# Will this change to a Trainium2 kernel pass its check?

The kernel runs 3 model parts in a row (beit, qwen317, starcoder3) on the 8 cores of one Trainium2 chip. It is written with Tile and Bass and kept as a source tree under src/, which a build step joins into one file. The check builds it, runs it in the instruction-level simulator with the race detector on, and compares the outputs with a reference. The source before the change passes.

## The change

~~~diff
--- a/src/beit/tail.py
+++ b/src/beit/tail.py
@@ -10,14 +10,15 @@
     nc, s = k.nc.tensor, k.sem
     nc.wait_ge(s[f"d_in{min(a, EARLY)}"], LAND[a] if a < EARLY else LAND[TILES - 1])
     if a == 2:
-        nc.wait_ge(s["d_ea"], TILES)
-    if a > 2:
-        nc.wait_ge(s["t_a"], a)
+        nc.wait_ge(s["d_ed"], 4)
+        nc.wait_ge(s["d_ea"], 4)
+    if a == 4:
+        nc.wait_ge(s["t_a"], 4)
     for j in range(FT):
         mm = nc.matmul(bank(k, a)[:, j * 16 : (j + 1) * 16], k.sb("b_recv")[:, a, j * 128 : (j + 1) * 128], k.sb("pick")[:, 0:16], start=True, stop=True)
     mm.then_inc(s["t_p"], 1)
 def bank(k, a):
-    return k.bank((0, 1, 3, 4, 5)[a])
+    return k.bank((0, 1, 6, 7, 5)[a])
 def reduce_dve(k, a):
     nc, s, tmp = k.nc.vector, k.sem, k.sb("b_ytmp")[:, a % 2, :, :]
     nc.wait_ge(s["t_p"], SUM[a])
--- a/src/qwen/attn.py
+++ b/src/qwen/attn.py
@@ -14,8 +14,7 @@
 def scores_pe(k, a):
     nc, s, qkT = k.nc.tensor, k.sem, k.sb("q_qkT")
     nc.wait_ge(s["q_td"], 2 * a + 1)
-    if a:
-        nc.wait_ge(s["q_ex"], 2 * a)
+    nc.wait_ge(*((s["q_ex"], 2) if a else (s["d_ea"], 5)))
     for g in range(2):
         ps = k.bank(3)[:, g * 256 : g * 256 + 128 * (a + 1)]
         if a:
@@ -28,7 +27,7 @@
     nc, s = k.nc.tensor, k.sem
     nc.wait_ge(s["q_nd"], 3 * a + 3)
     if a:
-        nc.wait_ge(s["q_pe"], a)
+        nc.wait_ge(s["x_ed"], 1)
     for g in range(2):
         for c in range(a + 1):
             at = (g * (a + 1) + c) * 128
@@ -39,7 +38,7 @@
     nc.wait_ge(s["q_pe"], a + 1)
     nc.wait_ge(s["q_v"], a + 1)
     if a:
-        nc.wait_ge(s["q_me"], a)
+        nc.wait_ge(s["x_ea"], 1)
     for g in range(2):
         for c in range(a + 1):
             mm = nc.matmul(k.bank(5)[:, g * 128 : (g + 1) * 128], k.sb("q_v")[:, c, :], k.sb("q_pT")[:, a, g * (a + 1) + c, :], start=c == 0, stop=c == a)
@@ -78,8 +77,8 @@
     nc, s, n = k.nc.vector, k.sem, 2 * (a + 1)
     nc.wait_ge(s["q_pt"], a + 1)
     nc.tensor_copy(k.sb("q_pT")[:, a, 0:n, :], k.bank_bf(4)[:, 0 : n * 128].rearrange("p (n t) -> p n t", n=n)).then_inc(s["q_pe"], 1)
-def mix_act(k, a):
-    nc, s = k.nc.scalar, k.sem
+def mix_dve(k, a):
+    nc, s = k.nc.vector, k.sem
     nc.wait_ge(s["q_mm"], a + 1)
-    nc.activation(k.sb("q_mixT")[:, a, :, :], k.bank(5)[:, 0:256].rearrange("p (g t) -> p g t", g=2), ACT.Copy).then_inc(s["q_me"], 1)
+    nc.tensor_copy(k.sb("q_mixT")[:, a, :, :], k.bank(5)[:, 0:256].rearrange("p (g t) -> p g t", g=2)).then_inc(s["q_me"], 1)
 
--- a/src/qwen/load.py
+++ b/src/qwen/load.py
@@ -1,24 +1,27 @@
 from src.beit.load import END as BEIT_END, rows
 from src.common.kit import MUL
-WQKV = BEIT_END
-WO = WQKV + 3
-WGU = WO + 1
-WDOWN = WGU + 6
+WQ = BEIT_END
+WGU = WQ + 1
+WGU2 = WGU + 3
+WO = WGU2 + 1
+WKV = WO + 1
+WGU3 = WKV + 2
+WDOWN = WGU3 + 2
 END = WDOWN + 6
+GATE_UP = (WGU, WGU + 1, WGU + 2, WGU2, WGU3, WGU3 + 1)
 SEMS = ("q_small_in",)
 def loads(k):
     mixed, normed, handed = (("a_in", 80),), (("h_in3", 16),), (("y_in1", 16), ("ss_in1", 16))
-    gate_up = (mixed, normed, normed, handed, handed, handed)
-    out = []
-    for name, lo, n in (("q", 0, 256), ("k", 256, 128), ("v", 384, 128)):
-        out.append((k.sb("q_wqkv")[:, :, lo : lo + n], rows(k, f"qwen317_w_{name}"), None))
-    out.append((k.sb("q_wo")[:], rows(k, "qwen317_w_o"), mixed))
-    for c in range(3):
-        for n, name in enumerate(("gate", "up")):
-            out.append((k.sb("q_wgu")[:, c, n, :, :], rows(k, f"qwen317_w_{name}")[:, :, c * 256 : (c + 1) * 256], gate_up[2 * c + n]))
+    def projection(name, lo, n, credits):
+        return k.sb("q_wqkv")[:, :, lo : lo + n], rows(k, f"qwen317_w_{name}"), credits
+    def gate_up(c, n, credits):
+        return k.sb("q_wgu")[:, c, n, :, :], rows(k, f"qwen317_w_{('gate', 'up')[n]}")[:, :, c * 256 : (c + 1) * 256], credits
+    out = [projection("q", 0, 256, None), gate_up(0, 0, None), gate_up(0, 1, None), gate_up(1, 0, None), gate_up(1, 1, mixed),
+           (k.sb("q_wo")[:], rows(k, "qwen317_w_o"), mixed), projection("k", 256, 128, mixed), projection("v", 384, 128, mixed),
+           gate_up(2, 0, normed), gate_up(2, 1, normed)]
     down = rows(k, "qwen317_w_down")
-    out += [(k.sb("q_wdown")[:, m, :], down[:, m, :], handed) for m in range(6)]
-    assert len(out) == END - WQKV
+    out += [(k.sb("q_wdown")[:, m, :], down[:, m, :], handed if m else normed) for m in range(6)]
+    assert len(out) == END - WQ
     return out
 def small_sp(k):
     s = k.sem["q_small_in"]
@@ -28,7 +31,7 @@
         k.nc.sync.dma_start(out=k.sb("q_gn")[:, n, :], in_=k.ins[f"qwen317_g_{name}"][:].partition_broadcast(128)).then_inc(s, 16)
 def tables_pool(k):
     nc, cs, gn, tab = k.nc.gpsimd, k.sb("q_cs"), k.sb("q_gn"), k.sb("q_tab")
-    nc.wait_ge(k.sem["o_p"], 4)
+    nc.wait_ge(k.sem["o_d"], 13)
     nc.wait_ge(k.sem["q_small_in"], 64)
     for t in range(4):
         half = slice(0, 64) if t in (0, 3) else slice(64, 128)
--- a/src/qwen/mlp.py
+++ b/src/qwen/mlp.py
@@ -9,8 +9,8 @@
 def up_pe(k, u):
     nc, s, a, c = k.nc.tensor, k.sem, u // CHUNKS, u % CHUNKS
     if a == 0:
-        stream.landed(k, nc, load.WGU + 2 * c)
-        stream.landed(k, nc, load.WGU + 2 * c + 1)
+        stream.landed(k, nc, load.GATE_UP[2 * c])
+        stream.landed(k, nc, load.GATE_UP[2 * c + 1])
     if c == 0:
         nc.wait_ge(s[f"h2_in{a}"], exchange.LANDED)
     if u >= 2:
--- a/src/qwen/oproj.py
+++ b/src/qwen/oproj.py
@@ -6,27 +6,25 @@
 from src.qwen.config import D, FT
 SEMS = ("x_o", "x_ed", "x_ea", "x_p", "x_d", "x_sq")
 REMOTE = ("o_in0", "o_in1", "h2_in0", "h2_in1")
-def pe(k, a):
+def pe(k, a, c0=0, c1=4):
     nc, s = k.nc.tensor, k.sem
-    if a == 0:
+    if a == 0 and c0 == 0:
         stream.landed(k, nc, load.WO)
     nc.wait_ge(s["q_me"], a + 1)
     if a:
         nc.wait_ge(s["x_ed"], 2)
         nc.wait_ge(s["x_ea"], 2)
-    for c in range(4):
+    for c in range(c0, c1):
+        if a == 0 and c < 2:
+            nc.wait_ge(s["q_pe"], 1)
         for g in range(2):
             mm = nc.matmul(k.bank(4 + c), k.sb("q_mixT")[:, a, g, :], k.sb("q_wo")[:, g, c * 512 : (c + 1) * 512], start=g == 0, stop=g == 1)
         mm.then_inc(s["x_o"], 1)
 def empty_dve(k, a):
-    if a == 0:
-        k.nc.vector.wait_ge(k.sem["h_sent"], 4 * exchange.SENT)
     for c in (0, 2):
         k.nc.vector.wait_ge(k.sem["x_o"], 4 * a + c + 1)
         k.nc.vector.tensor_copy(k.sb("q_part")[:, a, c * 512 : (c + 1) * 512], k.bank(4 + c)).then_inc(k.sem["x_ed"], 1)
 def empty_act(k, a):
-    if a == 0:
-        k.nc.scalar.wait_ge(k.sem["h_sent"], 4 * exchange.SENT)
     for c in (1, 3):
         k.nc.scalar.wait_ge(k.sem["x_o"], 4 * a + c + 1)
         k.nc.scalar.activation(k.sb("q_part")[:, a, c * 512 : (c + 1) * 512], k.bank(4 + c), ACT.Copy).then_inc(k.sem["x_ea"], 1)
--- a/src/qwen/plan.py
+++ b/src/qwen/plan.py
@@ -6,20 +6,22 @@
     weights, end = stack(W2, ("q_wqkv", (128, 16, 512), BF), ("q_wo", (128, 2, 2048), BF), ("q_wgu", (128, 3, 2, 16, 256), BF), ("q_wdown", (128, 6, 2048), BF))
     assert end == ACTS
     early, end = stack(TAIL, ("q_ss", (16, 2), F32), ("q_ss_all", (128, 2), F32), ("q_cs", (128, 2, 2, 64), BF), ("q_gn", (128, 2, 128), BF))
-    attn, end = stack(W1, ("q_tab", (128, 2, 4, 3, 64), F32), ("q_un", (128, 2, 512), F32), ("q_rope", (128, 2, 4, 3, 64), F32), ("q_junk", (128, 3, 128), BF),
-                      ("q_qk", (128, 2, 3, 128), BF), ("q_qkT", (128, 2, 3, 128), BF), ("q_v", (128, 2, 128), BF), ("q_p", (128, 2, 2, 256), BF),
-                      ("q_pT", (128, 2, 4, 128), BF), ("q_mixT", (128, 2, 2, 128), BF), ("q_small", (128, 64), F32))
-    assert end <= W1 + 27_136, end - W1
-    handed, _ = stack(W1 + 27_136, ("b_hg", (128, 2, 256), BF))
+    attn, end = stack(ACTS + 20_480, ("q_un", (128, 2, 512), F32), ("q_rope", (128, 4, 3, 64), F32), ("q_qk", (128, 2, 3, 128), BF), ("q_qkT", (128, 2, 3, 128), BF))
+    assert end == ACTS + 30_720
+    attn2, end = stack(ACTS + 34_816, ("q_junk", (128, 3, 128), BF), ("q_v", (128, 2, 128), BF), ("q_p", (128, 2, 2, 256), BF), ("q_pT", (128, 2, 4, 128), BF),
+                       ("q_small", (128, 64), F32))
+    assert end <= ACTS + 40_960
+    attn3, end = stack(ACTS + 45_568, ("b_hg", (128, 2, 256), BF), ("q_mixT", (128, 2, 2, 128), BF))
+    attn4, end = stack(ACTS + 49_152, ("q_tab", (128, 2, 4, 3, 64), F32))
     recv, end = stack(W1 + 35_328, ("q_recv_o", (128, 2, 2048), BF))
     assert end == W2
     recv2, _ = stack(W2, ("q_recv", (128, 2, 2048), BF))
     wide, _ = stack(ACTS, ("q_h_all", (128, 2, 8, 256), BF), ("q_h2_all", (128, 2, 8, 256), BF))
     turned = stack(ACTS + 8_192, ("q_hT0", (128, 16, 128), BF))[0] + stack(ACTS + 30_720, ("q_hT1", (128, 16, 128), BF))[0]
-    part, _ = stack(ACTS + 30_720, ("q_part", (128, 2, 2048), BF))
+    part, _ = stack(ACTS, ("q_part", (128, 2, 2048), BF))
     acts, end = stack(ACTS + 40_960, ("q_x1T", (128, 2, 256), F32), ("q_h2T", (128, 2, 256), BF), ("q_y1T", (128, 2, 384), BF), ("q_y1", (128, 2, 256), BF),
                       *mlp.ROWS, ("r_sq", (128, 2, 256), F32), ("r_g", (128, 2, 384), F32), ("r_tok", (128, 2, 64), F32), ("r_rs", (128, 2, 16), F32),
                       ("s_mom", (128, 2, 48), F32), ("s_h", (128, 2, 384), BF))
     assert end <= ACTS + 58_880, end - ACTS
-    return weights + early + attn + handed + recv + recv2 + wide + turned + part + acts
+    return weights + early + attn + attn2 + attn3 + attn4 + recv + recv2 + wide + turned + part + acts
 
--- a/src/qwen/qkv.py
+++ b/src/qwen/qkv.py
@@ -3,36 +3,31 @@
 from src.common.kit import ACT, ADD, MUL, SUB
 from src.qwen import load
 from src.qwen.config import DH, FT
-SEMS = ("q_gd", "q_ga", "q_qkv", "q_un", "q_v", "q_sq", "q_rot")
+SEMS = ("q_gd", "q_qkv", "q_un", "q_v", "q_sq", "q_rot")
 RS, SSU, FR, FS = 0, 2, 8, 16
 def order_dve(k, a):
-    order(k, k.nc.vector, a, 0)
-def order_act(k, a):
-    order(k, k.nc.scalar, a, 1)
-def order(k, engine, a, odd):
-    engine.wait_ge(k.sem[f"y_in{a}"], exchange.LANDED)
+    nc = k.nc.vector
+    nc.wait_ge(k.sem[f"y_in{a}"], exchange.LANDED)
     if a:
-        engine.wait_ge(k.sem["d_o"], 10)
-    for g in (odd, odd + 2):
+        nc.wait_ge(k.sem["d_o"], 10)
+    for g in range(4):
         out = k.sb(f"q_hT{a}")[:, 4 * g : 4 * g + 4, :].rearrange("p j (r q) -> p r j q", q=16)
         src = k.sb("q_h_all")[:, a, :, 64 * g : 64 * g + 64].rearrange("p r (j q) -> p r j q", q=16)
-        if odd:
-            engine.activation(out, src, ACT.Copy).then_inc(k.sem["q_ga"], 1)
-        else:
-            engine.tensor_copy(out, src).then_inc(k.sem["q_gd"], 1)
+        nc.tensor_copy(out, src).then_inc(k.sem["q_gd"], 1)
 def pe(k, a, j0, j1):
     nc, s = k.nc.tensor, k.sem
     for j in range(j0, j1):
         if a == 0 and j == 0:
-            for n in range(3):
-                stream.landed(k, nc, load.WQKV + n)
+            for n in (load.WQ, load.WKV, load.WKV + 1):
+                stream.landed(k, nc, n)
         if j % 4 == 0:
-            nc.wait_ge(s["q_ga" if j % 8 else "q_gd"], 2 * a + j // 8 + 1)
+            nc.wait_ge(s["q_gd"], 4 * a + j // 4 + 1)
         mm = nc.matmul(k.bank(a), k.sb(f"q_hT{a}")[:, j, :], k.sb("q_wqkv")[:, j, :], start=j == 0, stop=j == FT - 1)
     if j1 == FT:
         mm.then_inc(s["q_qkv"], 1)
 def root_act(k, a):
     nc, s, small = k.nc.scalar, k.sem, k.sb("q_small")
+    nc.wait_ge(s["h_sent"], 4 * exchange.SENT)
     nc.wait_ge(s[f"ss_in{a}"], exchange.LANDED)
     nc.activation(small[:, RS + a : RS + a + 1], k.sb("q_ss_all")[:, a : a + 1], ACT.Sqrt, bias=k.sb("eps6")[:], scale=1.0 / 1024).then_inc(s["root"], 1)
 def root_dve(k, a):
@@ -43,6 +38,7 @@
     nc, s, small = k.nc.scalar, k.sem, k.sb("q_small")
     nc.wait_ge(s["flip"], ROOT_QIN + a + 1)
     nc.wait_ge(s["q_qkv"], a + 1)
+    nc.wait_ge(s["d_sent"], 5 * exchange.SENT)
     nc.activation(k.sb("q_un")[:, a, :], k.bank(a), ACT.Copy, scale=small[:, RS + a : RS + a + 1]).then_inc(s["q_un"], 1)
     nc.wait_ge(s["q_un"], a + 1)
     for h in range(3):
@@ -57,10 +53,9 @@
     nc.tensor_copy(k.sb("q_v")[:, a, :], k.sb("q_un")[:, a, 3 * DH : 4 * DH]).then_inc(s["q_v"], 1)
 def rotate_dve(k, a):
     nc, s, small = k.nc.vector, k.sem, k.sb("q_small")
-    rope, tab, qk = k.sb("q_rope")[:, a, :, :, :], k.sb("q_tab"), k.sb("q_qk")
+    rope, tab, qk = k.sb("q_rope"), k.sb("q_tab"), k.sb("q_qk")
     nc.wait_ge(s["q_un"], a + 1)
-    if a == 0:
-        nc.wait_ge(s["q_tab"], 8)
+    nc.wait_ge(*((s["q_rot"], 7) if a else (s["q_tab"], 8)))
     u = k.sb("q_un")[:, a, 0 : 3 * DH].rearrange("p (h two c) -> p two h c", two=2, c=DH // 2)
     for t, half in enumerate((0, 1, 1, 0)):
         nc.tensor_tensor(rope[:, t, :, :], u[:, half, :, :], tab[:, a, t, :, :], MUL).then_inc(s["q_rot"], 1)
--- a/src/sections/first.py
+++ b/src/sections/first.py
@@ -10,6 +10,7 @@
 from src.qwen import load as q_load
 from src.qwen import oproj as q_oproj
 from src.qwen import qkv as q_qkv
+from src.star import load as s_load
 def pe(k):
     k.nc.tensor.wait_ge(k.sem["c_pool"], 4)
     clock.spin(k, 3, 6)
@@ -35,8 +36,9 @@
     q_qkv.pe(k, 1, 12, 16)
     q_attn.weights_pe(k, 0)
     q_attn.mix_pe(k, 0)
-    q_oproj.pe(k, 0)
+    q_oproj.pe(k, 0, 0, 2)
     q_attn.turn_pe(k, 1)
+    q_oproj.pe(k, 0, 2, 4)
     q_attn.scores_pe(k, 1)
     q_attn.weights_pe(k, 1)
     q_attn.mix_pe(k, 1)
@@ -59,17 +61,14 @@
             b_tail.square_act(k, a - 2)
         if a in (3, 4):
             b_tail.square_out(k, a - 3)
-    q_qkv.order_act(k, 0)
-    q_qkv.order_act(k, 1)
+    k.warm("Sqrt", 5)
     q_qkv.root_act(k, 0)
     q_qkv.root_act(k, 1)
     q_qkv.empty_act(k, 0)
     q_attn.soft_act(k, 0)
     q_qkv.empty_act(k, 1)
-    q_attn.mix_act(k, 0)
     q_oproj.empty_act(k, 0)
     q_attn.soft_act(k, 1)
-    q_attn.mix_act(k, 1)
     k.warm("Sqrt", 2)
     q_oproj.empty_act(k, 1)
     for a in range(5):
@@ -94,18 +93,20 @@
     q_qkv.root_dve(k, 0)
     q_qkv.root_dve(k, 1)
     q_qkv.rotate_dve(k, 0)
+    q_attn.turn_dve(k, 0)
+    q_attn.soft_dve(k, 0)
     for a in (2, 3, 4):
         b_tail.reduce_dve(k, a)
-    q_attn.turn_dve(k, 0)
-    q_attn.soft_dve(k, 0)
     q_attn.norm_dve(k, 0)
     q_attn.weights_dve(k, 0)
+    q_attn.mix_dve(k, 0)
     q_qkv.rotate_dve(k, 1)
+    q_oproj.empty_dve(k, 0)
     q_attn.turn_dve(k, 1)
     q_attn.soft_dve(k, 1)
-    q_oproj.empty_dve(k, 0)
     q_attn.norm_dve(k, 1)
     q_attn.weights_dve(k, 1)
+    q_attn.mix_dve(k, 1)
     q_oproj.empty_dve(k, 1)
     for a in (0, 1):
         q_oproj.rows_dve(k, a)
@@ -135,7 +136,7 @@
     consts.loads(k, k.nc.sync, 2)
     stream.issue(k, b_load.loads(k, k.nc.sync.partition_id()), b_load.SMALL)
     q_load.small_sp(k)
-    stream.issue(k, q_load.loads(k), b_load.END, b_load.END)
+    stream.issue(k, q_load.loads(k) + s_load.early(k), b_load.END, b_load.END)
     for name, count in (("x_p", 4), ("t_a", 9), ("root", counts.ROOT_QMLP + 2), ("x_d", 6), ("h2_in0", 16)):
         k.nc.sync.wait_ge(k.sem[name], count)
     k.nc.sync.nop().then_inc(k.sem["end1"], 1)
--- a/src/sections/second.py
+++ b/src/sections/second.py
@@ -1,13 +1,12 @@
 from src.beit import tail as b_tail
 from src.common import exchange, mlp, stream
-from src.qwen import load as q_load
 from src.qwen import mlp as q_mlp
 from src.star import load as s_load
 from src.star import mlp as s_mlp
 from src.star import norm as s_norm
 Q, S = q_mlp.M, s_mlp.M
-FIRST_USED = ("q_recv", "q_y1T", "q_y1", "m_hid", "m_silu", "s_mom", "s_t", "s_h", "s_h_all", "s_wup", "s_wdown", "s_bd", "s_res", "s_part", "s_recv", "s_xa", "s_xb", "s_xr")
-USED = (*FIRST_USED, "b_y0", "ident", "pick", "ones32", "twos32", "eps5", "eps6", "warm", "vecs2", "q_h2_all", "q_wgu", "q_wdown", "q_part", "q_x1T",
+FIRST_USED = ("q_recv", "q_y1T", "q_y1", "m_hid", "m_silu", "s_mom", "s_t", "s_h", "s_h_all", "s_wdown", "s_bd", "s_res", "s_part", "s_recv", "s_xa", "s_xb", "s_xr")
+USED = (*FIRST_USED, "s_wup", "b_y0", "ident", "pick", "ones32", "twos32", "eps5", "eps6", "warm", "vecs2", "q_h2_all", "q_wgu", "q_wdown", "q_part", "q_x1T",
         "r_sq", "r_g", "r_tok", "r_rs")
 def pe(k):
     for u in (0, 1, 2):
@@ -79,7 +78,7 @@
     s_mlp.bias_pool(k, 1)
 def sp(k):
     sp = k.nc.sync
-    stream.issue(k, s_load.loads(k), q_load.END, q_load.END)
+    stream.issue(k, s_load.loads(k), s_load.LATE, s_load.LATE)
     for name, count in (("m_ed", 7), ("m_ea", 7), ("f_p", 6)):
         sp.wait_ge(k.sem[name], count)
     sp.nop().then_inc(k.sem["end2"], 1)
--- a/src/star/load.py
+++ b/src/star/load.py
@@ -2,21 +2,25 @@
 from src.common.mlp import CHUNK, CHUNKS
 from src.qwen.load import END as QWEN_END
 WUP = QWEN_END
-BDOWN = WUP + CHUNKS
+LATE = WUP + CHUNKS
+BDOWN = LATE + 1
 WDOWN = BDOWN + 1
 END = WDOWN + 2 * CHUNKS
-def loads(k):
-    out = []
-    up, free = rows(k, "starcoder3_w_up"), (("x_p", 3), ("y_sent", 64), ("h2_in1", 16))
+LAST = 23
+def early(k):
+    out, up = [], rows(k, "starcoder3_w_up")
     for c in range(CHUNKS):
         at = slice(c * CHUNK, (c + 1) * CHUNK)
-        out.append((k.sb("s_wup")[:, :, at], up[:, :, at], free))
+        out.append((k.sb("s_wup")[:, 0:LAST, at], up[:, 0:LAST, at], (("u_m", 4),) if c < 2 else (("h2_in1", 16),)))
+    return out
+def loads(k):
+    out = [(k.sb("s_wup")[:, LAST, :], rows(k, "starcoder3_w_up")[:, LAST, :], (("x_p", 3),))]
     bias = k.ins["starcoder3_b_down"][:].rearrange("(j c) -> j c", j=8)
     out.append((k.sb("s_bd")[:], bias.unsqueeze(1).to_broadcast([8, 16, 384]), None))
     down = rows(k, "starcoder3_w_down")
-    windows = (("m_u", 4), ("p_in0", 16)), (("m_u", 6), ("h3_in0", 16)), (("p_in1", 16),)
+    windows = (("m_u", 4), ("p_in0", 16)), (("m_u", 5), ("h3_in0", 16)), (("m_u", 6), ("p_in1", 16))
     for m in range(2 * CHUNKS):
         out.append((k.sb("s_wdown")[:, m, :], down[:, m, :], windows[m // 2]))
-    assert len(out) == END - WUP
+    assert len(out) == END - LATE
     return out
 
--- a/src/star/mlp.py
+++ b/src/star/mlp.py
@@ -15,6 +15,7 @@
     nc, s, a, c, n = k.nc.tensor, k.sem, u // CHUNKS, u % CHUNKS, M.unit + u
     if a == 0:
         stream.landed(k, nc, load.WUP + c)
+        stream.landed(k, nc, load.LATE)
     if c == 0:
         nc.wait_ge(s[f"h3_in{a}"], exchange.LANDED)
     nc.wait_ge(s["m_h"], n - 1)
~~~

## Review

The change moves SBUF placements, PSUM banks, waits and the load order. Which files make up src/, and how are they named?

~~~text
$ wc -l src/*
    1 src/NAME
   82 src/beit/attn.py
    8 src/beit/config.py
   56 src/beit/fold.py
  102 src/beit/ln1.py
   41 src/beit/load.py
   62 src/beit/mlp.py
   97 src/beit/oproj.py
   25 src/beit/plan.py
   74 src/beit/tail.py
  206 src/build.py
   24 src/common/arena.py
    4 src/common/clock.py
   61 src/common/consts.py
    3 src/common/counts.py
   27 src/common/exchange.py
   23 src/common/kit.py
    5 src/common/layout.py
   44 src/common/mlp.py
   12 src/common/rows.py
    5 src/common/sems.py
   15 src/common/stream.py
   77 src/main.py
   84 src/qwen/attn.py
    7 src/qwen/config.py
   39 src/qwen/load.py
   33 src/qwen/mlp.py
   74 src/qwen/oproj.py
   24 src/qwen/plan.py
   75 src/qwen/qkv.py
  141 src/sections/first.py
   87 src/sections/second.py
   31 src/sections/third.py
    4 src/star/config.py
   21 src/star/load.py
   53 src/star/mlp.py
   89 src/star/norm.py
   15 src/star/plan.py
 1831 total
~~~

The listing shows 1831 lines in total, with src/sections/first.py at 141 lines. In which order do pe and act run their pieces in the first section before the change?

~~~text
$ cat -n src/sections/first.py | sed -n '1,80p'
1	from src.beit import attn as b_attn
2	from src.beit import fold as b_fold
3	from src.beit import ln1 as b_ln1
4	from src.beit import load as b_load
5	from src.beit import mlp as b_mlp
6	from src.beit import oproj as b_oproj
7	from src.beit import tail as b_tail
8	from src.common import clock, consts, counts, stream
9	from src.qwen import attn as q_attn
10	from src.qwen import load as q_load
11	from src.qwen import oproj as q_oproj
12	from src.qwen import qkv as q_qkv
13	def pe(k):
14	    k.nc.tensor.wait_ge(k.sem["c_pool"], 4)
15	    clock.spin(k, 3, 6)
16	    consts.pe(k, 0)
17	    clock.spin(k, 2, 3)
18	    b_ln1.pe(k)
19	    b_attn.pe(k)
20	    b_oproj.pe(k)
21	    b_mlp.up_pe(k)
22	    for a in range(5):
23	        b_mlp.down_pe(k, a)
24	        if a in (2, 3):
25	            b_tail.reduce_pe(k, a - 2)
26	        if a in (3, 4):
27	            b_tail.square_pe(k, a - 3)
28	    q_qkv.pe(k, 0, 0, 16)
29	    for a in (2, 3, 4):
30	        b_tail.reduce_pe(k, a)
31	    q_qkv.pe(k, 1, 0, 8)
32	    q_attn.turn_pe(k, 0)
33	    q_qkv.pe(k, 1, 8, 12)
34	    q_attn.scores_pe(k, 0)
35	    q_qkv.pe(k, 1, 12, 16)
36	    q_attn.weights_pe(k, 0)
37	    q_attn.mix_pe(k, 0)
38	    q_oproj.pe(k, 0)
39	    q_attn.turn_pe(k, 1)
40	    q_attn.scores_pe(k, 1)
41	    q_attn.weights_pe(k, 1)
42	    q_attn.mix_pe(k, 1)
43	    q_oproj.pe(k, 1)
44	    for a in range(5):
45	        b_tail.rows_pe(k, a)
46	    for a in (0, 1):
47	        q_oproj.sum_pe(k, a)
48	        q_oproj.square_pe(k, a)
49	def act(k):
50	    b_load.gains(k, k.nc.scalar)
51	    consts.loads(k, k.nc.scalar, 0)
52	    b_ln1.act(k)
53	    b_attn.act(k)
54	    b_oproj.act(k)
55	    b_mlp.up_act(k)
56	    for a in range(5):
57	        b_mlp.down_act(k, a)
58	        if a in (2, 3):
59	            b_tail.square_act(k, a - 2)
60	        if a in (3, 4):
61	            b_tail.square_out(k, a - 3)
62	    q_qkv.order_act(k, 0)
63	    q_qkv.order_act(k, 1)
64	    q_qkv.root_act(k, 0)
65	    q_qkv.root_act(k, 1)
66	    q_qkv.empty_act(k, 0)
67	    q_attn.soft_act(k, 0)
68	    q_qkv.empty_act(k, 1)
69	    q_attn.mix_act(k, 0)
70	    q_oproj.empty_act(k, 0)
71	    q_attn.soft_act(k, 1)
72	    q_attn.mix_act(k, 1)
73	    k.warm("Sqrt", 2)
74	    q_oproj.empty_act(k, 1)
75	    for a in range(5):
76	        b_tail.rows_act(k, a)
77	    for a in (0, 1):
78	        q_oproj.rows_act(k, a)
79	def dve(k):
80	    consts.dve(k)
~~~

The lines show that pe runs reduce_pe for 2 to 4 after q_qkv.pe for tile 0 and before the first of the three q_qkv.pe calls for tile 1. What does each tail piece wait for, and which banks does it use?

~~~text
$ cat -n src/beit/tail.py | sed -n '1,74p'
1	from src.beit.config import EARLY, FT, ORDER, TILES
2	from src.common import exchange, rows
3	from src.common.consts import column
4	from src.common.kit import ACT, ADD, MUL
5	SEMS = ("t_p", "t_d", "t_a", "t_g", "y_sent")
6	SUM = (1, 2, 5, 6, 7)
7	REMOTE = ("y_in0", "y_in1", "ss_in0", "ss_in1", "y0_in")
8	LAND = (16, 16, 16, 32, 48)
9	def reduce_pe(k, a):
10	    nc, s = k.nc.tensor, k.sem
11	    nc.wait_ge(s[f"d_in{min(a, EARLY)}"], LAND[a] if a < EARLY else LAND[TILES - 1])
12	    if a == 2:
13	        nc.wait_ge(s["d_ea"], TILES)
14	    if a > 2:
15	        nc.wait_ge(s["t_a"], a)
16	    for j in range(FT):
17	        mm = nc.matmul(bank(k, a)[:, j * 16 : (j + 1) * 16], k.sb("b_recv")[:, a, j * 128 : (j + 1) * 128], k.sb("pick")[:, 0:16], start=True, stop=True)
18	    mm.then_inc(s["t_p"], 1)
19	def bank(k, a):
20	    return k.bank((0, 1, 3, 4, 5)[a])
21	def reduce_dve(k, a):
22	    nc, s, tmp = k.nc.vector, k.sem, k.sb("b_ytmp")[:, a % 2, :, :]
23	    nc.wait_ge(s["t_p"], SUM[a])
24	    if a >= 2:
25	        nc.wait_ge(s["t_d"], 2 * a - 2)
26	    scale = k.sb("b_lsmT")[:].unsqueeze(2).to_broadcast([128, FT, 16])
27	    nc.tensor_tensor(tmp, bank(k, a)[:, 0:128].rearrange("p (j q) -> p j q", q=16), scale, MUL).then_inc(s["t_d"], 1)
28	    nc.wait_ge(s["t_d"], 2 * a + 1)
29	    nc.tensor_tensor(k.sb("b_y0T")[:, a, :], tmp.rearrange("p j q -> p (j q)"), k.sb("b_xbT")[:, a, :, :].rearrange("p j q -> p (j q)"), ADD).then_inc(s["t_d"], 1)
30	def square_act(k, a):
31	    nc, s = k.nc.scalar, k.sem
32	    nc.wait_ge(s["t_d"], 2 * a + 2)
33	    nc.activation(k.sb("b_ysq")[:, a, :], k.sb("b_y0T")[:, a, :], ACT.Square).then_inc(s["t_a"], 1)
34	def square_pe(k, a):
35	    nc, s = k.nc.tensor, k.sem
36	    nc.wait_ge(s["t_a"], a + 1)
37	    nc.wait_ge(s["d_ea" if a else "d_ed"], 3)
38	    for j in range(FT):
39	        mm = nc.matmul(k.bank(4 + a)[0:16, 0:1], k.sb("b_ysq")[:, a, j * 16 : (j + 1) * 16], k.sb("ones")[:, 0:1], start=j == 0, stop=j == FT - 1)
40	    mm.then_inc(s["t_p"], 1)
41	def square_out(k, a):
42	    nc, s = k.nc.scalar, k.sem
43	    nc.wait_ge(s["t_p"], a + 3)
44	    nc.activation(k.sb("q_ss")[:, a : a + 1], k.bank(4 + a)[0:16, 0:1], ACT.Copy).then_inc(s["t_a"], 1)
45	def gain_dve(k, a):
46	    nc, s = k.nc.vector, k.sem
47	    nc.wait_ge(s["t_d"], 2 * a + 2)
48	    out = k.sb("b_hg")[:, a, :].rearrange("p (n c) -> p n c", n=2)
49	    for n in range(2):
50	        op = nc.tensor_tensor(rows.tiles(out[:, n, :]), rows.tiles(k.sb("b_y0T")[:, a, :]), rows.each_token(column(k, "qwen317_g_a", 8 * n, 8), 8), MUL)
51	    op.then_inc(s["t_g"], 1)
52	def early_pool(k, a):
53	    k.nc.gpsimd.wait_ge(k.sem["t_g"], a + 1)
54	    exchange.spread(k, k.sb("q_h_all")[:, a, :, :], k.sb("b_hg")[:, a, :], "R p t -> S p R t", f"y_in{a}", "y_sent")
55	def square_pool(k, a):
56	    k.nc.gpsimd.wait_ge(k.sem["t_a"], a + 3)
57	    exchange.spread(k, k.sb("q_ss_all")[:, a : a + 1], k.sb("q_ss")[:, a : a + 1], "R q c -> S (R q) c", f"ss_in{a}", "y_sent")
58	def rows_pe(k, a):
59	    nc, s = k.nc.tensor, k.sem
60	    nc.wait_ge(s["t_d"], 2 * a + 2)
61	    nc.wait_ge(s["q_un"], 2)
62	    if a >= 2:
63	        nc.wait_ge(s["t_a"], a + 3)
64	    nc.transpose(k.bank_bf(a % 2)[:, 0:128], k.sb("b_y0T")[:, a, :], k.sb("ident")[:]).then_inc(s["t_p"], 1)
65	def rows_act(k, a):
66	    nc, s = k.nc.scalar, k.sem
67	    nc.wait_ge(s["t_p"], a + 8)
68	    nc.activation(k.sb("b_y0")[:, a, :], k.bank_bf(a % 2)[:, 0:128], ACT.Copy).then_inc(s["t_a"], 1)
69	def rows_pool(k):
70	    def place(a):
71	        tile = k.y0_all[ORDER[a] * 128 : ORDER[a] * 128 + 128, :]
72	        return lambda rank: tile[16 * rank : 16 * rank + 16, :].rearrange("q (j f) -> j q f", j=FT)
73	    k.nc.gpsimd.wait_ge(k.sem["t_a"], 9)
74	    exchange.to_first(k, [(place(a), k.sb("b_y0")[:, a, :]) for a in range(TILES)], "y0_in")
~~~

The change adds a d_ea 5 wait to the scores of tile 0 and puts the weight and mix waits of tile 1 on x_ed and x_ea. How does src/qwen/attn.py use banks 3, 4 and 5 before the change?

~~~text
$ cat -n src/qwen/attn.py | sed -n '1,80p'
1	from src.common.kit import ACT, ADD, FREE, MAX, MUL
2	from src.qwen.config import DH, SCALE
3	from src.qwen.qkv import FR, FS
4	SEMS = ("q_tab", "q_t", "q_td", "q_s", "q_sd", "q_ex", "q_nd", "q_pt", "q_pe", "q_mm", "q_me")
5	MX, SUM = 20, 28
6	def turn_pe(k, a):
7	    nc, s = k.nc.tensor, k.sem
8	    nc.wait_ge(s["q_rot"], 7 * a + 7)
9	    if a:
10	        nc.wait_ge(s["q_td"], 1)
11	    for h in range(3):
12	        t = nc.transpose(k.bank_bf(2)[:, h * 128 : (h + 1) * 128], k.sb("q_qk")[:, a, h, :], k.sb("ident")[:])
13	    t.then_inc(s["q_t"], 1)
14	def scores_pe(k, a):
15	    nc, s, qkT = k.nc.tensor, k.sem, k.sb("q_qkT")
16	    nc.wait_ge(s["q_td"], 2 * a + 1)
17	    if a:
18	        nc.wait_ge(s["q_ex"], 2 * a)
19	    for g in range(2):
20	        ps = k.bank(3)[:, g * 256 : g * 256 + 128 * (a + 1)]
21	        if a:
22	            nc.matmul(ps[:, 0:128], qkT[:, a, g, :], qkT[:, 0, 2, :], start=True, stop=True)
23	        diag = ps[:, a * 128 : (a + 1) * 128]
24	        nc.matmul(diag, k.sb("ident")[:], k.sb("mask")[:], start=True, stop=False)
25	        mm = nc.matmul(diag, qkT[:, a, g, :], qkT[:, a, 2, :], start=False, stop=True)
26	    mm.then_inc(s["q_s"], 1)
27	def weights_pe(k, a):
28	    nc, s = k.nc.tensor, k.sem
29	    nc.wait_ge(s["q_nd"], 3 * a + 3)
30	    if a:
31	        nc.wait_ge(s["q_pe"], a)
32	    for g in range(2):
33	        for c in range(a + 1):
34	            at = (g * (a + 1) + c) * 128
35	            t = nc.transpose(k.bank_bf(4)[:, at : at + 128], k.sb("q_p")[:, a, g, c * 128 : (c + 1) * 128], k.sb("ident")[:])
36	    t.then_inc(s["q_pt"], 1)
37	def mix_pe(k, a):
38	    nc, s = k.nc.tensor, k.sem
39	    nc.wait_ge(s["q_pe"], a + 1)
40	    nc.wait_ge(s["q_v"], a + 1)
41	    if a:
42	        nc.wait_ge(s["q_me"], a)
43	    for g in range(2):
44	        for c in range(a + 1):
45	            mm = nc.matmul(k.bank(5)[:, g * 128 : (g + 1) * 128], k.sb("q_v")[:, c, :], k.sb("q_pT")[:, a, g * (a + 1) + c, :], start=c == 0, stop=c == a)
46	    mm.then_inc(s["q_mm"], 1)
47	def turn_dve(k, a):
48	    nc, s = k.nc.vector, k.sem
49	    nc.wait_ge(s["q_t"], a + 1)
50	    nc.tensor_copy(k.sb("q_qkT")[:, a, :, :], k.bank_bf(2)[:, 0:384].rearrange("p (h t) -> p h t", h=3)).then_inc(s["q_td"], 1)
51	    small = k.sb("q_small")
52	    nc.tensor_scalar(small[:, FS + 2 * a : FS + 2 * a + 2], small[:, FR + 4 * a : FR + 4 * a + 2], SCALE, 0.0, MUL, ADD).then_inc(s["q_td"], 1)
53	def soft_dve(k, a):
54	    nc, s, small = k.nc.vector, k.sem, k.sb("q_small")
55	    mx = small[:, MX + 2 * a : MX + 2 * a + 2]
56	    nc.wait_ge(s["q_s"], a + 1)
57	    nc.tensor_reduce(mx, k.bank(3)[:, 0:512].rearrange("p (g r) -> p g r", g=2)[:, :, 0 : 128 * (a + 1)], axis=FREE, op=MAX, negate=True).then_inc(s["q_sd"], 1)
58	    nc.wait_ge(s["q_sd"], 2 * a + 1)
59	    nc.wait_ge(s["q_td"], 2 * a + 2)
60	    nc.tensor_tensor(mx, mx, small[:, FS + 2 * a : FS + 2 * a + 2], MUL).then_inc(s["q_sd"], 1)
61	def soft_act(k, a):
62	    nc, s, small = k.nc.scalar, k.sem, k.sb("q_small")
63	    nc.wait_ge(s["q_sd"], 2 * a + 2)
64	    for g in range(2):
65	        n = 2 * a + g
66	        nc.activation(k.sb("q_p")[:, a, g, 0 : 128 * (a + 1)], k.bank(3)[:, g * 256 : g * 256 + 128 * (a + 1)], ACT.Exp, bias=small[:, MX + n : MX + n + 1],
67	                      scale=small[:, FS + n : FS + n + 1], accum_out=small[:, SUM + n : SUM + n + 1]).then_inc(s["q_ex"], 1)
68	def norm_dve(k, a):
69	    nc, s, small = k.nc.vector, k.sem, k.sb("q_small")
70	    tot = small[:, SUM + 2 * a : SUM + 2 * a + 2]
71	    nc.wait_ge(s["q_ex"], 2 * a + 2)
72	    nc.reciprocal(tot, tot).then_inc(s["q_nd"], 1)
73	    nc.wait_ge(s["q_nd"], 3 * a + 1)
74	    for g in range(2):
75	        p = k.sb("q_p")[:, a, g, 0 : 128 * (a + 1)]
76	        nc.tensor_scalar(p, p, tot[:, g : g + 1], 0.0, MUL, ADD).then_inc(s["q_nd"], 1)
77	def weights_dve(k, a):
78	    nc, s, n = k.nc.vector, k.sem, 2 * (a + 1)
79	    nc.wait_ge(s["q_pt"], a + 1)
80	    nc.tensor_copy(k.sb("q_pT")[:, a, 0:n, :], k.bank_bf(4)[:, 0 : n * 128].rearrange("p (n t) -> p n t", n=n)).then_inc(s["q_pe"], 1)
~~~

The change drops the h_sent waits of the o projection and splits its pe piece by banks. What does src/qwen/oproj.py do with banks 4 to 7, q_part, x_ed and x_ea?

~~~text
$ cat -n src/qwen/oproj.py | sed -n '1,74p'
1	from src.common import exchange, rows, stream
2	from src.common.consts import column
3	from src.common.counts import ROOT_QMLP, STAT_QMLP
4	from src.common.kit import ACT, ADD, FREE, MUL
5	from src.qwen import load
6	from src.qwen.config import D, FT
7	SEMS = ("x_o", "x_ed", "x_ea", "x_p", "x_d", "x_sq")
8	REMOTE = ("o_in0", "o_in1", "h2_in0", "h2_in1")
9	def pe(k, a):
10	    nc, s = k.nc.tensor, k.sem
11	    if a == 0:
12	        stream.landed(k, nc, load.WO)
13	    nc.wait_ge(s["q_me"], a + 1)
14	    if a:
15	        nc.wait_ge(s["x_ed"], 2)
16	        nc.wait_ge(s["x_ea"], 2)
17	    for c in range(4):
18	        for g in range(2):
19	            mm = nc.matmul(k.bank(4 + c), k.sb("q_mixT")[:, a, g, :], k.sb("q_wo")[:, g, c * 512 : (c + 1) * 512], start=g == 0, stop=g == 1)
20	        mm.then_inc(s["x_o"], 1)
21	def empty_dve(k, a):
22	    if a == 0:
23	        k.nc.vector.wait_ge(k.sem["h_sent"], 4 * exchange.SENT)
24	    for c in (0, 2):
25	        k.nc.vector.wait_ge(k.sem["x_o"], 4 * a + c + 1)
26	        k.nc.vector.tensor_copy(k.sb("q_part")[:, a, c * 512 : (c + 1) * 512], k.bank(4 + c)).then_inc(k.sem["x_ed"], 1)
27	def empty_act(k, a):
28	    if a == 0:
29	        k.nc.scalar.wait_ge(k.sem["h_sent"], 4 * exchange.SENT)
30	    for c in (1, 3):
31	        k.nc.scalar.wait_ge(k.sem["x_o"], 4 * a + c + 1)
32	        k.nc.scalar.activation(k.sb("q_part")[:, a, c * 512 : (c + 1) * 512], k.bank(4 + c), ACT.Copy).then_inc(k.sem["x_ea"], 1)
33	def empty_pool(k, a):
34	    nc, s = k.nc.gpsimd, k.sem
35	    nc.wait_ge(s["x_ed"], 2 * a + 2)
36	    nc.wait_ge(s["x_ea"], 2 * a + 2)
37	    exchange.scatter(k, k.sb("q_recv_o")[:, a, :], k.sb("q_part")[:, a, :], "R (S q) c -> S (R q) c", f"o_in{a}", "p_sent")
38	def sum_pe(k, a):
39	    nc, s = k.nc.tensor, k.sem
40	    nc.wait_ge(s[f"o_in{a}"], exchange.LANDED)
41	    if a == 0:
42	        nc.wait_ge(s["q_ex"], 4)
43	    else:
44	        nc.wait_ge(s["root"], ROOT_QMLP + 1)
45	    rows.add_up(k, k.bank(3), k.sb("q_recv_o")[:, a, :], FT).then_inc(s["x_p"], 1)
46	def square_pe(k, a):
47	    nc, s = k.nc.tensor, k.sem
48	    nc.wait_ge(s["stat"], STAT_QMLP + a + 1)
49	    nc.matmul(k.bank(3)[:, 256:272], k.sb("ones32")[:].to_broadcast([128, 128]), k.sb("r_tok")[:, a, 0:16], start=True, stop=True).then_inc(s["x_p"], 1)
50	def rows_dve(k, a):
51	    nc, s, x1 = k.nc.vector, k.sem, k.sb("q_x1T")[:, a, :]
52	    nc.wait_ge(s["x_p"], 2 * a + 1)
53	    y0 = k.sb("b_y0T")[:, a, :].unsqueeze(1).to_broadcast([128, 2, 128])
54	    nc.tensor_tensor(x1.rearrange("p (n c) -> p n c", n=2), k.bank(3)[:, 0:256].rearrange("p (n c) -> p n c", n=2), y0, ADD).then_inc(s["x_d"], 1)
55	    nc.wait_ge(s["x_d"], 3 * a + 1)
56	    gain = rows.each_token(column(k, "qwen317_g_m", 0, FT), FT)
57	    nc.tensor_tensor(rows.tiles(k.sb("r_g")[:, a, 0:256]), rows.tiles(x1), gain, MUL).then_inc(s["x_d"], 1)
58	    nc.wait_ge(s["x_sq"], a + 1)
59	    nc.tensor_reduce(k.sb("r_tok")[:, a, 0:16], rows.by_token(k.sb("r_sq")[:, a, :]), axis=FREE, op=ADD).then_inc(s["stat"], 1)
60	def rows_act(k, a):
61	    nc, s = k.nc.scalar, k.sem
62	    nc.wait_ge(s["x_d"], 3 * a + 1)
63	    nc.activation(k.sb("r_sq")[:, a, :], k.sb("q_x1T")[:, a, :], ACT.Square).then_inc(s["x_sq"], 1)
64	    nc.wait_ge(s["x_p"], 2 * a + 2)
65	    nc.activation(k.sb("r_rs")[:, a, :], k.bank(3)[:, 256:272], ACT.Sqrt, bias=k.sb("eps6")[:], scale=1.0 / D).then_inc(s["root"], 1)
66	def norm_dve(k, a):
67	    nc, s, rs = k.nc.vector, k.sem, k.sb("r_rs")[:, a, :]
68	    nc.wait_ge(s["root"], ROOT_QMLP + a + 1)
69	    nc.reciprocal(rs, rs).then_inc(s["flip"], 1)
70	    nc.wait_ge(s["flip"], ROOT_QMLP + a + 1)
71	    nc.tensor_tensor(rows.tiles(k.sb("q_h2T")[:, a, :]), rows.tiles(k.sb("r_g")[:, a, 0:256]), rows.each_tile(rs, FT), MUL).then_inc(s["x_d"], 1)
72	def norm_pool(k, a):
73	    k.nc.gpsimd.wait_ge(k.sem["x_d"], 3 * a + 3)
74	    exchange.spread(k, k.sb("q_h2_all")[:, a, :, :], k.sb("q_h2T")[:, a, :], "R p c -> S p R c", f"h2_in{a}", "sent")
~~~

The change folds order_act into order_dve and makes q_rope one buffer for both tiles. Which waits does src/qwen/qkv.py have before the change?

~~~text
$ cat -n src/qwen/qkv.py | sed -n '1,75p'
1	from src.common import exchange, stream
2	from src.common.counts import ROOT_QIN, ROOT_QK
3	from src.common.kit import ACT, ADD, MUL, SUB
4	from src.qwen import load
5	from src.qwen.config import DH, FT
6	SEMS = ("q_gd", "q_ga", "q_qkv", "q_un", "q_v", "q_sq", "q_rot")
7	RS, SSU, FR, FS = 0, 2, 8, 16
8	def order_dve(k, a):
9	    order(k, k.nc.vector, a, 0)
10	def order_act(k, a):
11	    order(k, k.nc.scalar, a, 1)
12	def order(k, engine, a, odd):
13	    engine.wait_ge(k.sem[f"y_in{a}"], exchange.LANDED)
14	    if a:
15	        engine.wait_ge(k.sem["d_o"], 10)
16	    for g in (odd, odd + 2):
17	        out = k.sb(f"q_hT{a}")[:, 4 * g : 4 * g + 4, :].rearrange("p j (r q) -> p r j q", q=16)
18	        src = k.sb("q_h_all")[:, a, :, 64 * g : 64 * g + 64].rearrange("p r (j q) -> p r j q", q=16)
19	        if odd:
20	            engine.activation(out, src, ACT.Copy).then_inc(k.sem["q_ga"], 1)
21	        else:
22	            engine.tensor_copy(out, src).then_inc(k.sem["q_gd"], 1)
23	def pe(k, a, j0, j1):
24	    nc, s = k.nc.tensor, k.sem
25	    for j in range(j0, j1):
26	        if a == 0 and j == 0:
27	            for n in range(3):
28	                stream.landed(k, nc, load.WQKV + n)
29	        if j % 4 == 0:
30	            nc.wait_ge(s["q_ga" if j % 8 else "q_gd"], 2 * a + j // 8 + 1)
31	        mm = nc.matmul(k.bank(a), k.sb(f"q_hT{a}")[:, j, :], k.sb("q_wqkv")[:, j, :], start=j == 0, stop=j == FT - 1)
32	    if j1 == FT:
33	        mm.then_inc(s["q_qkv"], 1)
34	def root_act(k, a):
35	    nc, s, small = k.nc.scalar, k.sem, k.sb("q_small")
36	    nc.wait_ge(s[f"ss_in{a}"], exchange.LANDED)
37	    nc.activation(small[:, RS + a : RS + a + 1], k.sb("q_ss_all")[:, a : a + 1], ACT.Sqrt, bias=k.sb("eps6")[:], scale=1.0 / 1024).then_inc(s["root"], 1)
38	def root_dve(k, a):
39	    nc, s, rs = k.nc.vector, k.sem, k.sb("q_small")[:, RS + a : RS + a + 1]
40	    nc.wait_ge(s["root"], ROOT_QIN + a + 1)
41	    nc.reciprocal(rs, rs).then_inc(s["flip"], 1)
42	def empty_act(k, a):
43	    nc, s, small = k.nc.scalar, k.sem, k.sb("q_small")
44	    nc.wait_ge(s["flip"], ROOT_QIN + a + 1)
45	    nc.wait_ge(s["q_qkv"], a + 1)
46	    nc.activation(k.sb("q_un")[:, a, :], k.bank(a), ACT.Copy, scale=small[:, RS + a : RS + a + 1]).then_inc(s["q_un"], 1)
47	    nc.wait_ge(s["q_un"], a + 1)
48	    for h in range(3):
49	        nc.activation(k.sb("q_junk")[:, h, :], k.sb("q_un")[:, a, h * DH : (h + 1) * DH], ACT.Square,
50	                      accum_out=small[:, SSU + 3 * a + h : SSU + 3 * a + h + 1]).then_inc(s["q_sq"], 1)
51	    nc.wait_ge(s["q_sq"], 3 * a + 3)
52	    nc.activation(small[:, FR + 4 * a : FR + 4 * a + 3], small[:, SSU + 3 * a : SSU + 3 * a + 3], ACT.Sqrt, bias=k.sb("eps6")[:], scale=1.0 / DH).then_inc(s["root"], 1)
53	    k.warm("Exp", a)
54	def value_pool(k, a):
55	    nc, s = k.nc.gpsimd, k.sem
56	    nc.wait_ge(s["q_un"], a + 1)
57	    nc.tensor_copy(k.sb("q_v")[:, a, :], k.sb("q_un")[:, a, 3 * DH : 4 * DH]).then_inc(s["q_v"], 1)
58	def rotate_dve(k, a):
59	    nc, s, small = k.nc.vector, k.sem, k.sb("q_small")
60	    rope, tab, qk = k.sb("q_rope")[:, a, :, :, :], k.sb("q_tab"), k.sb("q_qk")
61	    nc.wait_ge(s["q_un"], a + 1)
62	    if a == 0:
63	        nc.wait_ge(s["q_tab"], 8)
64	    u = k.sb("q_un")[:, a, 0 : 3 * DH].rearrange("p (h two c) -> p two h c", two=2, c=DH // 2)
65	    for t, half in enumerate((0, 1, 1, 0)):
66	        nc.tensor_tensor(rope[:, t, :, :], u[:, half, :, :], tab[:, a, t, :, :], MUL).then_inc(s["q_rot"], 1)
67	    for n, op in enumerate((SUB, ADD)):
68	        nc.wait_ge(s["q_rot"], 7 * a + 2 * n + 2)
69	        nc.tensor_tensor(qk[:, a, :, n * 64 : n * 64 + 64], rope[:, 2 * n, :, :], rope[:, 2 * n + 1, :, :], op).then_inc(s["q_rot"], 1)
70	    fr = small[:, FR + 4 * a : FR + 4 * a + 3]
71	    nc.wait_ge(s["root"], ROOT_QK + a + 1)
72	    nc.reciprocal(fr, fr).then_inc(s["flip"], 1)
73	    nc.wait_ge(s["flip"], ROOT_QK + a + 1)
74	    nc.wait_ge(s["q_rot"], 7 * a + 6)
75	    nc.tensor_scalar(qk[:, a, 2, :], qk[:, a, 2, :], fr[:, 2:3], 0.0, MUL, ADD).then_inc(s["q_rot"], 1)
~~~

The change puts d_ed 4 and d_ea 4 into reduce_pe(2) and d_ea 5 into scores_pe(0); their increments are likely in the BEiT MLP. Who increments d_ed, d_ea, d_o and d_sent in src/beit/mlp.py?

~~~text
$ cat -n src/beit/mlp.py | sed -n '1,62p'
1	from src.beit import load
2	from src.beit.config import FT, MT, TILES
3	from src.beit.oproj import PIECE, RESIDUAL
4	from src.common import clock, exchange, stream
5	from src.common.consts import column
6	from src.common.kit import ACT
7	SEMS = ("u_m", "u_g", "d_o", "d_ed", "d_ea", "d_sent")
8	REMOTE = ("d_in0", "d_in1", "d_in2")
9	LOW = 3
10	PAIR = (0, 2, 4, 6, 2)
11	def up_pe(k):
12	    nc, s, h2T = k.nc.tensor, k.sem, k.sb("b_h2T_all")
13	    clock.spin(k, 3, 10)
14	    stream.landed(k, nc, load.WUP)
15	    for p in range(FT // PIECE):
16	        nc.wait_ge(s[f"h_in{p}"], exchange.LANDED)
17	        if p == 0:
18	            nc.wait_ge(s["o_d"], RESIDUAL + 2 * TILES)
19	            nc.wait_ge(s["o_a"], 2 + FT // 2)
20	        for m in range(MT):
21	            for j in range(p * PIECE, (p + 1) * PIECE):
22	                for n, (a0, a1) in enumerate(((0, LOW), (LOW, TILES))):
23	                    rhs = h2T[:, :, j, a0 * 16 : a1 * 16].rearrange("p r (a q) -> p a r q", q=16)
24	                    mm = nc.matmul(k.bank(2 * m + n)[:, 0 : (a1 - a0) * 128], k.sb("b_wup")[:, j, m * 128 : (m + 1) * 128], rhs, start=j == 0, stop=j == FT - 1)
25	            if p == FT // PIECE - 1:
26	                mm.then_inc(s["u_m"], 1)
27	def up_act(k):
28	    nc, s = k.nc.scalar, k.sem
29	    for m in range(MT):
30	        nc.wait_ge(s["u_m"], m + 1)
31	        for n, (a0, a1) in enumerate(((0, LOW), (LOW, TILES))):
32	            nc.activation(k.sb("b_hidT")[:, m, a0 * 128 : a1 * 128], k.bank(2 * m + n)[:, 0 : (a1 - a0) * 128], ACT.Gelu_apprx_tanh,
33	                          bias=column(k, "beit_b_up", m)).then_inc(s["u_g"], 1)
34	def down_pe(k, a):
35	    nc, s = k.nc.tensor, k.sem
36	    if a == 0:
37	        stream.landed(k, nc, load.WDOWN)
38	    if a == TILES - 1:
39	        nc.wait_ge(s["d_ed"], 2)
40	        nc.wait_ge(s["d_ea"], 2)
41	    for n in range(2):
42	        for m in range(MT):
43	            if a == 0 and n == 0:
44	                nc.wait_ge(s["u_g"], 2 * (m + 1))
45	            mm = nc.matmul(k.bank(PAIR[a] + n), k.sb("b_hidT")[:, m, a * 128 : (a + 1) * 128], k.sb("b_wdown")[:, m, n * 512 : (n + 1) * 512], start=m == 0, stop=m == MT - 1)
46	        mm.then_inc(s["d_o"], 1)
47	def down_dve(k, a):
48	    nc, s = k.nc.vector, k.sem
49	    if a == 0:
50	        nc.wait_ge(s["a_sent"], exchange.SENT * TILES)
51	    nc.wait_ge(s["d_o"], 2 * a + 1)
52	    nc.tensor_copy(k.sb("b_part")[:, a, 0:512], k.bank(PAIR[a])).then_inc(s["d_ed"], 1)
53	def down_act(k, a):
54	    nc, s = k.nc.scalar, k.sem
55	    if a == 0:
56	        nc.wait_ge(s["a_sent"], exchange.SENT * TILES)
57	    nc.wait_ge(s["d_o"], 2 * a + 2)
58	    nc.activation(k.sb("b_part")[:, a, 512:1024], k.bank(PAIR[a] + 1), ACT.Copy).then_inc(s["d_ea"], 1)
59	def down_pool(k, a):
60	    k.nc.gpsimd.wait_ge(k.sem["d_ed"], a + 1)
61	    k.nc.gpsimd.wait_ge(k.sem["d_ea"], a + 1)
62	    exchange.scatter(k, k.sb("b_recv")[:, a, :], k.sb("b_part")[:, a, :], "R (S q) f -> S (R q) f", f"d_in{min(a, 2)}", "d_sent")
~~~

The change moves q_qk, q_junk, b_hg, q_mixT and q_tab into ACTS and q_part to the start of ACTS. Which other BEiT tensors lie at the same offsets in src/beit/plan.py?

~~~text
$ cat -n src/beit/plan.py | sed -n '1,25p'
1	from src.common.arena import stack
2	from src.common.kit import BF, F32
3	from src.common.layout import ACTS, TAIL, W1
4	def plan():
5	    weights, _ = stack(W1, ("b_toep", (128, 2, 1152), BF), ("b_wqkv", (128, 3, 8, 128), BF), ("b_wo", (128, 8, 1024), BF),
6	                       ("b_wup", (128, 8, 512), BF), ("b_wdown", (128, 4, 1024), BF))
7	    folded, _ = stack(W1 + 35_328, ("b_wf", (128, 3, 8, 128), BF), ("b_bvb", (128, 128), F32), ("b_vrow", (1, 128), F32), ("b_one", (1, 128), F32),
8	                      ("b_kb", (128, 1), F32))
9	    weights2, _ = stack(ACTS + 40_960, ("b_p", (128, 3, 640), BF))
10	    packs, _ = stack(ACTS + 55_296, ("vec_rows0", (128, 128), BF), ("vec_rows1", (128, 128), BF), ("vec_rows2", (128, 128), BF))
11	    first, _ = stack(ACTS, ("b_x", (128, 5, 1024), BF), ("b_hT", (128, 8, 640), BF))
12	    attn, end = stack(ACTS + 20_480, ("b_qT", (128, 2, 640), BF), ("b_kT", (128, 640), BF), ("b_v", (128, 5, 128), BF),
13	                      ("b_pT", (128, 2, 640), BF), ("b_mix", (128, 5, 128), BF), ("b_gb", (128, 2, 8), BF), ("b_g32", (128, 8), F32))
14	    assert end <= ACTS + 30_720
15	    ring, _ = stack(ACTS + 30_720, ("b_h", (128, 5, 1024), BF))
16	    mlp, _ = stack(ACTS, ("b_h2T_all", (128, 8, 8, 80), BF), ("b_recv", (128, 5, 1024), BF), ("b_part", (128, 5, 1024), BF),
17	                   ("b_hidT", (128, 4, 640), BF), ("b_h2", (80, 1024), BF), ("b_h2T", (128, 8, 80), BF))
18	    keep, end = stack(ACTS + 40_960, ("b_x1", (80, 1024), F32), ("b_xb", (80, 1024), F32), ("b_bo", (80, 1024), BF),
19	                      ("b_lsa", (80, 1024), BF), ("b_mixo", (80, 1024), BF), ("b_mixT", (128, 8, 80), BF), ("b_bv", (128, 128), BF),
20	                      ("b_xown", (80, 1024), BF), ("b_bn", (128, 5, 2, 6), F32), ("b_mv", (128, 5, 2), F32), ("b_rs", (128, 5), F32),
21	                      ("b_nmax", (128, 10), F32), ("b_sum", (128, 10), F32), ("b_rec", (128, 10), F32), ("b_q8", (128, 1), F32),
22	                      ("b_bdl", (128, 8), F32), ("b_lsmT", (128, 8), F32), ("b_xbT", (128, 5, 8, 16), F32), ("b_y0T", (128, 5, 128), BF),
23	                      ("b_ytmp", (128, 2, 8, 16), F32), ("b_ysq", (128, 2, 128), BF), ("b_y0", (128, 5, 128), BF))
24	    assert end <= TAIL, end - ACTS
25	    return weights + weights2 + packs + folded + first + attn + ring + mlp + keep
~~~

The early loads of s_wup may now land while other tensors still live at its bytes. Where does src/star/plan.py place s_wup and its neighbours?

~~~text
$ cat -n src/star/plan.py | sed -n '1,15p'
1	from src.common.arena import stack
2	from src.common.kit import BF, F32
3	from src.common.layout import ACTS, W1, W2
4	def plan():
5	    up, end = stack(W1, ("s_wup", (128, 24, 768), BF), ("s_bd", (128, 384), BF), ("s_res", (128, 2, 384), F32),
6	                    ("s_xa", (128, 256), BF), ("s_xb", (128, 384), BF), ("s_xr", (128, 2, 384), BF))
7	    assert end <= W2
8	    recv, end = stack(W2 + 8_192, ("s_recv", (128, 2, 3072), BF), ("s_y2", (128, 2, 384), BF), ("s_t", (128, 2, 256), F32))
9	    assert end <= W2 + 24_576
10	    down, _ = stack(W2 + 24_576, ("s_wdown", (128, 6, 3072), BF))
11	    outs, end = stack(W2 + 73_728, ("y2_sb", (128, 2, 8, 384), BF))
12	    assert end <= ACTS
13	    wide, end = stack(ACTS + 16_384, ("s_h_all", (128, 2, 8, 384), BF), ("s_part", (128, 2, 3072), BF))
14	    assert end == ACTS + 40_960
15	    return up + recv + down + outs + wide
~~~

The o projection of BEiT sends h parts and sets h_sent and o_d. How does src/beit/oproj.py use b_h2, b_h2T and o_d?

~~~text
$ cat -n src/beit/oproj.py | sed -n '1,80p'
1	from src.beit import load
2	from src.beit.config import FT, OWN, TILES
3	from src.common import clock, exchange, stream
4	from src.common.consts import column
5	from src.common.counts import ROOT_LN2, STAT_LN2
6	from src.common.kit import ACT, ADD, MUL, SUB
7	SEMS = ("o_p", "o_d", "o_a", "o_xb", "h_sent")
8	RESIDUAL = 19
9	QUARTERS, QUARTER = 4, 256
10	REMOTE = ("h_in0", "h_in1", "h_in2", "h_in3")
11	HALF = FT // 2
12	PIECE = 2
13	def pe(k):
14	    nc, s, ident, mixo, h2 = k.nc.tensor, k.sem, k.sb("ident"), k.sb("b_mixo"), k.sb("b_h2")
15	    clock.spin(k, 5, 10)
16	    nc.wait_ge(s["a_in"], exchange.LANDED * TILES)
17	    turn(nc, (k.bank_bf(0), k.bank_bf(1)), mixo, ident, s["o_p"])
18	    nc.wait_ge(s["o_d"], 1)
19	    nc.wait_ge(s["o_a"], 1)
20	    for n in range(QUARTERS):
21	        for j in range(FT):
22	            if n == 0 and j % HALF == 0:
23	                stream.landed(k, nc, load.WO + j // HALF)
24	            mm = nc.matmul(quarter(k, n), k.sb("b_mixT")[:, j, :], k.sb("b_wo")[:, j, n * QUARTER : (n + 1) * QUARTER], start=j == 0, stop=j == FT - 1)
25	        mm.then_inc(s["o_p"], 1)
26	    turn(nc, (k.bank_bf(4), k.bank_bf(5)), h2, ident, s["o_p"], ((s["o_d"], 15), (s["o_a"], 2)))
27	    nc.wait_ge(s["o_d"], 12)
28	    for j in range(FT):
29	        t = nc.transpose(k.bank(6 + j // HALF)[:, j % HALF * OWN : (j % HALF + 1) * OWN], k.sb("b_x1")[:, j * 128 : (j + 1) * 128], k.sb("ident32")[0:OWN, 0:OWN])
30	        if j % HALF == HALF - 1:
31	            t.then_inc(s["o_p"], 1)
32	def quarter(k, n):
33	    return k.bank(n)[0:OWN, 0:QUARTER]
34	def residual_pool(k):
35	    nc, s, xb = k.nc.gpsimd, k.sem["o_xb"], k.sb("b_xb")
36	    nc.wait_ge(k.sem["l_ve"], TILES)
37	    for n in range(7):
38	        stream.landed(k, nc, load.SMALL + n)
39	    nc.tensor_tensor(xb[:], k.sb("b_bo")[:], k.sb("b_lsa")[:], MUL).then_inc(s, 1)
40	    nc.wait_ge(s, 1)
41	    nc.tensor_tensor(xb[:], xb[:], k.sb("b_xown")[:], ADD).then_inc(s, 1)
42	def turn(nc, banks, src, ident, done, ready=None):
43	    for j in range(FT):
44	        if ready and j % HALF == 0:
45	            nc.wait_ge(*ready[j // HALF])
46	        t = nc.transpose(banks[j // HALF][:, j % HALF * OWN : (j % HALF + 1) * OWN], src[:, j * 128 : (j + 1) * 128], ident[0:OWN, 0:OWN])
47	        if j % HALF == HALF - 1:
48	            t.then_inc(done, 1)
49	def dve(k):
50	    nc, s, x1, xb = k.nc.vector, k.sem, k.sb("b_x1"), k.sb("b_xb")
51	    bn, mv, rs = k.sb("b_bn")[0:OWN], k.sb("b_mv")[0:OWN], k.sb("b_rs")[0:OWN]
52	    nc.wait_ge(s["o_p"], 1)
53	    nc.tensor_copy(k.sb("b_mixT")[:, 0:HALF, :], k.bank_bf(0)[:, 0 : HALF * OWN].rearrange("p (j t) -> p j t", t=OWN)).then_inc(s["o_d"], 1)
54	    nc.wait_ge(s["o_xb"], 2)
55	    for n in range(QUARTERS):
56	        at = slice(n * QUARTER, (n + 1) * QUARTER)
57	        nc.wait_ge(s["o_p"], 3 + n)
58	        nc.tensor_tensor(x1[:, at], quarter(k, n), k.sb("b_lsa")[:, at], MUL).then_inc(s["o_d"], 1)
59	        nc.wait_ge(s["o_d"], 3 * n + 2)
60	        nc.tensor_tensor(x1[:, at], x1[:, at], xb[:, at], ADD).then_inc(s["o_d"], 1)
61	        nc.wait_ge(s["o_d"], 3 * n + 3)
62	        nc.bn_stats(out=bn[:, n // 2, n % 2, :], in_=x1[:, at]).then_inc(s["o_d"], 1)
63	    nc.wait_ge(s["o_d"], 13)
64	    nc.bn_aggr(out=mv[:, 0, :], in_=bn[:, 0:2, :, :].rearrange("p a b c -> p (a b) c")).then_inc(s["stat"], 1)
65	    nc.wait_ge(s["root"], ROOT_LN2 + 1)
66	    nc.reciprocal(rs[:, 0:1], rs[:, 0:1]).then_inc(s["flip"], 1)
67	    nc.wait_ge(s["flip"], ROOT_LN2 + 1)
68	    nc.scalar_tensor_tensor(rs[:, 1:2], mv[:, 0, 0:1], -1.0, rs[:, 0:1], MUL, MUL).then_inc(s["o_d"], 1)
69	    nc.tensor_scalar(k.sb("b_h2")[:, 0:512], x1[:, 0:512], mv[:, 0, 0:1], rs[:, 0:1], SUB, MUL).then_inc(s["o_d"], 1)
70	    nc.wait_ge(s["o_p"], 7)
71	    for j in range(HALF):
72	        nc.tensor_scalar(k.sb("b_h2T")[:, j, :], k.bank_bf(4)[:, j * OWN : (j + 1) * OWN], column(k, "beit_g_m", j), column(k, "beit_b_m", j), MUL, ADD).then_inc(s["o_d"], 1)
73	    for h in range(2):
74	        nc.wait_ge(s["o_p"], 9 + h)
75	        src = k.bank(6 + h)[:, 0 : HALF * OWN].rearrange("p (j a q) -> p a j q", j=HALF, q=16)
76	        out = k.sb("b_xbT")[:, :, h * HALF : (h + 1) * HALF, :]
77	        for a in range(TILES):
78	            bias = k.sb("b_bdl")[:, h * HALF : (h + 1) * HALF].unsqueeze(2).to_broadcast([128, HALF, 16])
79	            nc.tensor_tensor(out[:, a, :, :], src[:, a, :, :], bias, ADD).then_inc(s["o_d"], 1)
80	def act(k):
~~~

Offsets give q_y1 at ACTS+45568 with 1024 bytes, exactly where b_hg now lies; the old s_wup credit y_sent 64 is dropped, and no lines printed show a y_sent wait. Who writes q_y1, and behind which waits?

~~~text
$ cat -n src/star/norm.py | sed -n '1,80p'
1	from src.common import exchange, rows
2	from src.common.consts import column
3	from src.common.counts import ROOT_STAR, STAT_STAR
4	from src.common.kit import ACT, ADD, FREE, MUL, SUB
5	from src.star.config import D, FT, WRAP
6	SEMS = ("f_p", "f_d", "f_sq", "f_x", "f_rows")
7	REMOTE = ("h3_in0", "h3_in1", "y1_in")
8	ROWS, RES = 256, 384
9	def sum_pe(k, a):
10	    nc, s = k.nc.tensor, k.sem
11	    nc.wait_ge(s[f"p_in{a}"], exchange.LANDED)
12	    nc.wait_ge(*((s["f_d"], 4) if a else (s["root"], ROOT_STAR)))
13	    rows.add_up(k, k.bank(3), k.sb("q_recv")[:, a, :], WRAP).then_inc(s["f_p"], 1)
14	def out_dve(k, a):
15	    nc, s, y1 = k.nc.vector, k.sem, k.sb("q_y1T")[:, a, 0:256]
16	    nc.wait_ge(s["f_p"], 3 * a + 1)
17	    nc.tensor_tensor(y1, k.bank(3)[:, 0:256], k.sb("q_x1T")[:, a, :], ADD).then_inc(s["f_d"], 1)
18	    nc.wait_ge(s["f_d"], 8 * a + 1)
19	    tok = k.sb("r_tok")[:, a, :].rearrange("p (h s q) -> p s h q", h=2, q=16)
20	    halves = y1.rearrange("p (h n q) -> p h q n", h=2, q=16)
21	    nc.tensor_reduce(tok[:, 0, :, :], halves, axis=FREE, op=ADD)
22	    nc.wait_ge(s["f_sq"], a + 1)
23	    nc.tensor_reduce(tok[:, 1, :, :], k.sb("r_sq")[:, a, :].rearrange("p (h n q) -> p h q n", h=2, q=16), axis=FREE, op=ADD).then_inc(s["stat"], 1)
24	def out_act(k, a):
25	    nc, s = k.nc.scalar, k.sem
26	    nc.wait_ge(s["f_d"], 8 * a + 1)
27	    nc.activation(k.sb("r_sq")[:, a, :], k.sb("q_y1T")[:, a, 0:256], ACT.Square).then_inc(s["f_sq"], 1)
28	def order_dve(k, a):
29	    nc, s, y1 = k.nc.vector, k.sem, k.sb("q_y1T")[:, a, :]
30	    nc.tensor_copy(y1[:, 256:384], y1[:, 0:128]).then_inc(s["f_x"], 1)
31	    if a:
32	        nc.wait_ge(s["f_rows"], 2)
33	    nc.tensor_copy(k.sb("s_xa")[:].rearrange("p (t j q) -> p t j q", t=2, q=16), y1[:, 0:256].rearrange("p (j t q) -> p t j q", t=2, q=16))
34	    nc.wait_ge(s["f_x"], 2 * a + 1)
35	    nc.tensor_copy(k.sb("s_xb")[:].rearrange("p (t j q) -> p t j q", t=3, q=16), y1.rearrange("p (j t q) -> p t j q", t=3, q=16)).then_inc(s["f_x"], 1)
36	def rows_pe(k, a):
37	    nc, s, ps = k.nc.tensor, k.sem, k.bank_bf(2)
38	    nc.wait_ge(s["f_x"], 2 * a + 2)
39	    for n in range(5):
40	        src = k.sb("s_xa")[:, n * 128 : (n + 1) * 128] if n < 2 else k.sb("s_xb")[:, (n - 2) * 128 : (n - 1) * 128]
41	        t = nc.transpose(ps[:, n * 128 : (n + 1) * 128], src, k.sb("ident")[:])
42	    t.then_inc(s["f_p"], 1)
43	def total_pe(k, a):
44	    nc, s, tok = k.nc.tensor, k.sem, k.sb("r_tok")[:, a, :]
45	    nc.wait_ge(s["stat"], STAT_STAR + a + 1)
46	    nc.matmul(k.bank(3)[:, 256:288], k.sb("twos32")[:].to_broadcast([128, 128]), tok[:, 0:32], start=True, stop=False)
47	    nc.matmul(k.bank(3)[:, 256:288], k.sb("ones32")[:].to_broadcast([128, 128]), tok[:, 32:64], start=False, stop=True).then_inc(s["f_p"], 1)
48	def rows_act(k, a):
49	    nc, s = k.nc.scalar, k.sem
50	    nc.wait_ge(s["f_p"], 3 * a + 3)
51	    nc.activation(k.sb("q_y1")[:, a, :], k.bank_bf(2)[:, 0:ROWS], ACT.Copy).then_inc(s["f_rows"], 1)
52	    nc.activation(k.sb("s_xr")[:, a, :], k.bank_bf(2)[:, ROWS : ROWS + RES], ACT.Copy).then_inc(s["f_rows"], 1)
53	def rows_pool(k, a):
54	    k.nc.gpsimd.wait_ge(k.sem["f_rows"], 2 * a + 1)
55	    def place(rank):
56	        return k.y1_all[a * 128 + 16 * rank : a * 128 + 16 * rank + 16, :].rearrange("q (j c) -> j q c", j=8)
57	    exchange.to_first(k, [(place, k.sb("q_y1")[:, a, :])], "y1_in")
58	def moments_dve(k, a):
59	    nc, s, ps = k.nc.vector, k.sem, k.bank(3)
60	    mean, sq, var = (k.sb("s_mom")[:, a, n * 16 : (n + 1) * 16] for n in range(3))
61	    nc.wait_ge(s["f_p"], 3 * a + 2)
62	    nc.tensor_scalar(mean, ps[:, 256:272], 1.0 / D, 0.0, MUL, ADD).then_inc(s["f_d"], 1)
63	    nc.wait_ge(s["f_d"], 8 * a + 2)
64	    nc.tensor_tensor(sq, mean, mean, MUL).then_inc(s["f_d"], 1)
65	    nc.wait_ge(s["f_d"], 8 * a + 3)
66	    nc.scalar_tensor_tensor(var, ps[:, 272:288], 1.0 / D, sq, MUL, SUB).then_inc(s["f_d"], 1)
67	def root_act(k, a):
68	    nc, s = k.nc.scalar, k.sem
69	    nc.wait_ge(s["f_d"], 8 * a + 4)
70	    nc.activation(k.sb("r_rs")[:, a, :], k.sb("s_mom")[:, a, 32:48], ACT.Sqrt, bias=k.sb("eps5")[:]).then_inc(s["root"], 1)
71	def norm_dve(k, a):
72	    nc, s, rs, y1 = k.nc.vector, k.sem, k.sb("r_rs")[:, a, :], k.sb("q_y1T")[:, a, 0:256]
73	    t, g, h = k.sb("s_t")[:, a, :], k.sb("r_g")[:, a, :], k.sb("s_h")[:, a, :]
74	    nc.tensor_tensor(rows.tiles(t), rows.tiles(y1), rows.each_tile(k.sb("s_mom")[:, a, 0:16], WRAP), SUB).then_inc(s["f_d"], 1)
75	    nc.wait_ge(s["root"], ROOT_STAR + a + 1)
76	    nc.reciprocal(rs, rs).then_inc(s["flip"], 1)
77	    nc.wait_ge(s["flip"], ROOT_STAR + a + 1)
78	    nc.wait_ge(s["f_d"], 8 * a + 5)
79	    nc.tensor_tensor(rows.tiles(t), rows.tiles(t), rows.each_tile(rs, WRAP), MUL).then_inc(s["f_d"], 1)
80	    nc.wait_ge(s["f_d"], 8 * a + 6)
~~~

The act engine writes q_y1 at src/star/norm.py:51 behind f_p, with p_in0 upstream. Do the semaphore waits and raises of src/beit/oproj.py show any engine besides vector that raises o_d?

~~~text
$ grep -rnE '^def (act|pool)|s\["(o_d|o_a|h_sent|o_xb)"\]|h_sent|k\.sem\["|engine|nc = |nc, s|o_a' src/beit/oproj.py
7:SEMS = ("o_p", "o_d", "o_a", "o_xb", "h_sent")
14:    nc, s, ident, mixo, h2 = k.nc.tensor, k.sem, k.sb("ident"), k.sb("b_mixo"), k.sb("b_h2")
18:    nc.wait_ge(s["o_d"], 1)
19:    nc.wait_ge(s["o_a"], 1)
26:    turn(nc, (k.bank_bf(4), k.bank_bf(5)), h2, ident, s["o_p"], ((s["o_d"], 15), (s["o_a"], 2)))
27:    nc.wait_ge(s["o_d"], 12)
35:    nc, s, xb = k.nc.gpsimd, k.sem["o_xb"], k.sb("b_xb")
36:    nc.wait_ge(k.sem["l_ve"], TILES)
50:    nc, s, x1, xb = k.nc.vector, k.sem, k.sb("b_x1"), k.sb("b_xb")
53:    nc.tensor_copy(k.sb("b_mixT")[:, 0:HALF, :], k.bank_bf(0)[:, 0 : HALF * OWN].rearrange("p (j t) -> p j t", t=OWN)).then_inc(s["o_d"], 1)
54:    nc.wait_ge(s["o_xb"], 2)
58:        nc.tensor_tensor(x1[:, at], quarter(k, n), k.sb("b_lsa")[:, at], MUL).then_inc(s["o_d"], 1)
59:        nc.wait_ge(s["o_d"], 3 * n + 2)
60:        nc.tensor_tensor(x1[:, at], x1[:, at], xb[:, at], ADD).then_inc(s["o_d"], 1)
61:        nc.wait_ge(s["o_d"], 3 * n + 3)
62:        nc.bn_stats(out=bn[:, n // 2, n % 2, :], in_=x1[:, at]).then_inc(s["o_d"], 1)
63:    nc.wait_ge(s["o_d"], 13)
68:    nc.scalar_tensor_tensor(rs[:, 1:2], mv[:, 0, 0:1], -1.0, rs[:, 0:1], MUL, MUL).then_inc(s["o_d"], 1)
69:    nc.tensor_scalar(k.sb("b_h2")[:, 0:512], x1[:, 0:512], mv[:, 0, 0:1], rs[:, 0:1], SUB, MUL).then_inc(s["o_d"], 1)
72:        nc.tensor_scalar(k.sb("b_h2T")[:, j, :], k.bank_bf(4)[:, j * OWN : (j + 1) * OWN], column(k, "beit_g_m", j), column(k, "beit_b_m", j), MUL, ADD).then_inc(s["o_d"], 1)
79:            nc.tensor_tensor(out[:, a, :, :], src[:, a, :, :], bias, ADD).then_inc(s["o_d"], 1)
80:def act(k):
81:    nc, s = k.nc.scalar, k.sem
83:    nc.activation(k.sb("b_mixT")[:, HALF:FT, :], k.bank_bf(1)[:, 0 : HALF * OWN].rearrange("p (j t) -> p j t", t=OWN), ACT.Copy).then_inc(s["o_a"], 1)
86:    nc.wait_ge(s["o_d"], 14)
87:    nc.activation(k.sb("b_h2")[:, 512:1024], k.sb("b_x1")[:, 512:1024], ACT.Identity, bias=k.sb("b_rs")[0:OWN, 1:2], scale=k.sb("b_rs")[0:OWN, 0:1]).then_inc(s["o_a"], 1)
91:                      bias=column(k, "beit_b_m", HALF + j), scale=column(k, "beit_g_m", HALF + j)).then_inc(s["o_a"], 1)
92:def pool(k):
95:        k.nc.gpsimd.wait_ge(k.sem["o_a" if on_act else "o_d"], (p + 1) * PIECE - HALF + 2 if on_act else 15 + (p + 1) * PIECE)
97:        exchange.spread(k, k.sb("b_h2T_all")[:, :, at, :], k.sb("b_h2T")[:, at, :], "R p j t -> S p R j t", f"h_in{p}", "h_sent")
~~~

All o_d raises lie on vector. What does the check say of the changed kernel, with the b_hg and q_y1 overlap the heaviest risk?

## Verdict

1. The change repacks Qwen tensors into ACTS, moves PSUM banks, puts order and mix copies on vector, and loads s_wup early.
2. s_wup rows 0 to 22 end at W1+35328 (23*1536), where q_recv_o starts; u_m 4 follows the pe reads of b_wo and b_wup; b_wdown, read later, starts at W1+35328. Row 23 waits for x_p 3, after both sums.
3. q_un over b_part: d_sent 5 * SENT in empty_act, passed on by q_un. q_p and q_pT over b_h2T: h_sent 4 * SENT in root_act. q_tab over b_bo, b_lsa, b_mixo: o_d 13, raised by vector in order (oproj 53 to 62). q_part over q_h_all: x_o follows q_gd 8.
4. Banks 6 and 7: d_ed 4, d_ea 4. Bank 5: t_a 4 is square_out(1). Bank 3: d_ea 5, then q_ex 2. Banks 4 and 5 again: x_ed 1, x_ea 1. Vector waits on t_d after reading banks 5 to 7.
5. Order: rotate_dve(1) precedes empty_dve(0), so turn_pe(1) between the o-projection halves blocks nothing.
6. Heaviest: q_y1 lies on b_hg without y_sent; p_in0 from every core likely follows y_in landing. Still open, but likely harmless.

Forecast: passes.

## The check

~~~text
tile_stack_beit_qwen317_starcoder3.py: 36 modules, 1665 lines
Relative error of output 0 in the simulator: 3.366e-03
Relative error of output 1 in the simulator: 4.791e-03
Relative error of output 2 in the simulator: 5.373e-03
1 passed
~~~

## What the pass rests on

The check passed, with errors of 3.366e-03 to 5.373e-03. Next come lines 150 to 200 of the DMA engines page, for sends from one queue; they are not printed here.

~~~text
$ cat -n docs/trainium-docs/engines/05-dma-engines.md | sed -n '150,200p'
(library or docs, not printed)
~~~

Which lines of the changed src/qwen/qkv.py carry the waits before q_un and q_rope, and does d_sent occur once there?

~~~text
$ grep -rnE wait_ge src/qwen/qkv.py
10:    nc.wait_ge(k.sem[f"y_in{a}"], exchange.LANDED)
12:        nc.wait_ge(k.sem["d_o"], 10)
24:            nc.wait_ge(s["q_gd"], 4 * a + j // 4 + 1)
30:    nc.wait_ge(s["h_sent"], 4 * exchange.SENT)
31:    nc.wait_ge(s[f"ss_in{a}"], exchange.LANDED)
35:    nc.wait_ge(s["root"], ROOT_QIN + a + 1)
39:    nc.wait_ge(s["flip"], ROOT_QIN + a + 1)
40:    nc.wait_ge(s["q_qkv"], a + 1)
41:    nc.wait_ge(s["d_sent"], 5 * exchange.SENT)
43:    nc.wait_ge(s["q_un"], a + 1)
47:    nc.wait_ge(s["q_sq"], 3 * a + 3)
52:    nc.wait_ge(s["q_un"], a + 1)
57:    nc.wait_ge(s["q_un"], a + 1)
58:    nc.wait_ge(*((s["q_rot"], 7) if a else (s["q_tab"], 8)))
63:        nc.wait_ge(s["q_rot"], 7 * a + 2 * n + 2)
66:    nc.wait_ge(s["root"], ROOT_QK + a + 1)
68:    nc.wait_ge(s["flip"], ROOT_QK + a + 1)
69:    nc.wait_ge(s["q_rot"], 7 * a + 6)
~~~

The grep showed d_sent once, at line 41 of src/qwen/qkv.py. The open question for this run: does anything else order the b_part sends before the Qwen writes that now share their bytes?

The wait on d_sent 80 in empty_act keeps the sends of b_part (ACTS+20480 to 30720) complete before q_un, q_rope, q_qk and q_qkT are written there. The arrivals y_in0 and y_in1 need the BEiT parts of tiles 0 and 1, while the sends of tiles 2 to 4 may still read b_part from ACTS+24576 on, where vector writes q_rope. Without the wait, the race detector should likely name a send of b_part and a write of q_rope or q_qk.

~~~diff
--- a/src/qwen/qkv.py
+++ b/src/qwen/qkv.py
@@ -38,7 +38,6 @@
     nc, s, small = k.nc.scalar, k.sem, k.sb("q_small")
     nc.wait_ge(s["flip"], ROOT_QIN + a + 1)
     nc.wait_ge(s["q_qkv"], a + 1)
-    nc.wait_ge(s["d_sent"], 5 * exchange.SENT)
     nc.activation(k.sb("q_un")[:, a, :], k.bank(a), ACT.Copy, scale=small[:, RS + a : RS + a + 1]).then_inc(s["q_un"], 1)
     nc.wait_ge(s["q_un"], a + 1)
     for h in range(3):
~~~

Likely a data race: RaceCondition between the remote send that reads b_part tile 2, 3 or 4 and the vector write of q_rope or q_qk in rotate_dve(0), src/qwen/qkv.py.

~~~text
tile_stack_beit_qwen317_starcoder3.py: 36 modules, 1664 lines
E   concourse.bass_interp.WorkerRaceCondition: Worker process crashed during simulation: 1 (exit code 1), 2 (exit code 1), 3 (exit code 1), 4 (exit code 1), 5 (exit code 1), 6 (exit code 1), 7 (exit code 1), 8 (exit code 1)
E   Worker 1 raised bass_rust.RaceCondition: Single-core race (core 0)
E   WRITE(timed_kernel/q_rope_171) without proper synchronization with prior op READ(timed_kernel/b_part_136) that updates d_sent to 48, but this WRITE only waited on d_sent >= 0. The prior op reads the source of core 0's remote-DMA group 11: 8 of 8 directions arrived; core 0 semaphore 208: arrival value 2, this WRITE is ordered after 0; core 3 semaphore 208: arrival value 6, this WRITE is ordered after 0; core 4 semaphore 208: arrival value 6, this WRITE is ordered after 0; core 2 semaphore 208: arrival value 8, this WRITE is ordered after 0; core 6 semaphore 208: arrival value 8, this WRITE is ordered after 0; core 1 semaphore 208: arrival value 8, this WRITE is ordered after 0; core 5 semaphore 208: arrival value 8, this WRITE is ordered after 0; core 7 semaphore 208: arrival value 8, this WRITE is ordered after 0 (semaphore values counted in increments since the start of the program).
E   Prior Instruction I-1838 :  PL RemoteDMABroadcastHostgenTriggerAnt wait:S[d_ea]>=3 out=[dt.bfloat16@timed_kernel/b_recv_135_set+2048:[[5120, 128], [1, 1024]]] in=[dt.bfloat16@timed_kernel/b_part_136_set+2048:[[5120, 128], [1, 1024]]] contiguous_bytes=2048 remote_sem=208 remote_sem_name=d_in2 local_sem_update=SyncUpdate(sync_type='semaphore', id=156, ant_name='d_sent', update_mode='sem-add-imm', update_value=16, update_reg=None) src_stride_d=4194304 src_stride_i=262144 src_stride_j=0 dst_stride_s=4194304 dst_stride_i=262144 dst_stride_j=0 dim_i=16 dim_j=1 dst_shared=False cce=0 cce_dtype=0 replica_group_size=8 port_peer_only=False  layer=timed_kernel
E   Current Instruction I-1663 : DVE TensorTensor wait:S[q_tab]>=8 out=[dt.float32@timed_kernel/q_rope_171_set:[[768, 128], [1, 192]]] in=[dt.float32@timed_kernel/q_un_170_set:[[1024, 128], [128, 3], [1, 64]], dt.float32@timed_kernel/q_tab_181_set:[[1536, 128], [1, 192]]] op=AluOpType.mult  update:S[q_rot]++1 layer=timed_kernel
E   Prior READ AP: PhysicalAccessPattern(ap=[[5120, 16], [1, 1024]], offset=2048, dtype=dt.bfloat16, dynamic_ap_info=None, memref='timed_kernel/b_part_136', memsetref='timed_kernel/b_part_136_set', shape_register=None, bass_ap=None)
E   Current WRITE AP: PhysicalAccessPattern(ap=[[768, 128], [1, 192]], offset=0, dtype=dt.float32, dynamic_ap_info=None, memref='timed_kernel/q_rope_171', memsetref='timed_kernel/q_rope_171_set', shape_register=None, bass_ap=None)
E   Shadow view of prior READ:908
E   Shadow view of current WRITE:1144
E   Prior Instruction Traceback:
E     File "test_sim_stack_beit_qwen317_starcoder3.py", line 1161, in test_tile_stack_beit_qwen317_starcoder3
E       _rtest()
E     File "test_sim_stack_beit_qwen317_starcoder3.py", line 867, in test_tile_stack_beit_qwen317_starcoder3
E       _ret = tile_stack_beit_qwen317_starcoder3_kernel(tc, ins, outs)
E     File "src/main.py:60, in tile_stack_beit_qwen317_starcoder3_kernel
E       sections_first__pool(k)
E     File "src/sections/first.py:122, in sections_first__pool
E       beit_mlp__down_pool(k, a)
E     File "src/beit/mlp.py:62, in beit_mlp__down_pool
E       common_exchange__scatter(k, k.sb("b_recv")[:, a, :], k.sb("b_part")[:, a, :], "R (S q) f -> S (R q) f", f"d_in{min(a, 2)}", "d_sent")
E     File "src/common/exchange.py:9, in common_exchange__scatter
E       k.nc.gpsimd.remote_dma_broadcast_einops(out, src, k.sem[landed], k.sem[sent], rearrange=pattern, sizes=sizes or None)
E     File "concourse/bass.py", line 830, in remote_dma_broadcast_einops
E   Current Instruction Traceback:
E     File "test_sim_stack_beit_qwen317_starcoder3.py", line 1161, in test_tile_stack_beit_qwen317_starcoder3
E       _rtest()
E     File "test_sim_stack_beit_qwen317_starcoder3.py", line 867, in test_tile_stack_beit_qwen317_starcoder3
E       _ret = tile_stack_beit_qwen317_starcoder3_kernel(tc, ins, outs)
E     File "src/main.py:59, in tile_stack_beit_qwen317_starcoder3_kernel
E       sections_first__dve(k)
E     File "src/sections/first.py:95, in sections_first__dve
E       qwen_qkv__rotate_dve(k, 0)
E     File "src/qwen/qkv.py:60, in qwen_qkv__rotate_dve
E       nc.tensor_tensor(rope[:, t, :, :], u[:, half, :, :], tab[:, a, t, :, :], common_kit__MUL).then_inc(s["q_rot"], 1)
E   caused by RuntimeError: in instruction I-1663: OpDebugInfo(OpDebugInfoData { op_name: None, tensorizer_id: None, filename: Some("tile_stack_beit_qwen317_starcoder3.py"), lineno: Some(905), bass_funcname: Some("qwen_qkv__rotate_dve"), kernel_name: Some("test_tile_stack_beit_qwen317_starcoder3:timed_kernel"), 
E   (The other workers' errors are in this exception's `raised`, and on stderr.)
1 failed
~~~

## Why

In src/qwen/plan.py the change places q_rope at ACTS+24576, inside the bytes of b_part (ACTS+20480 to 30720), which down_pool in src/beit/mlp.py sends out. In src/qwen/qkv.py, empty_act waits for d_sent at 5 * exchange.SENT before it raises q_un, and rotate_dve waits for q_un before it writes q_rope. The changed kernel passed; with that one wait removed, worker 1 raised RaceCondition between the send of b_part tile 2, which takes d_sent to 48, and the vector write of q_rope. The runs do not isolate the moved PSUM banks, the early s_wup loads or q_y1 placed on b_hg.

In these runs, q_rope on b_part's bytes held with the d_sent wait ahead of q_un and failed without it, while the source before the change kept q_rope in W1, apart from b_part.

Read before the verdict: src/sections/first.py:1-80, src/beit/tail.py:1-74, src/qwen/attn.py:1-80, src/qwen/oproj.py:1-74, src/qwen/qkv.py:1-75, src/beit/mlp.py:1-62, src/beit/plan.py:1-25, src/star/plan.py:1-15, src/beit/oproj.py:1-80, src/star/norm.py:1-80.
